# Will this change to a Trainium2 kernel pass its check?

The kernel runs 3 model parts in a row (granite350, mixerl, yuan) on the 8 cores of one Trainium2 chip. It is written with Tile and Bass and kept as a source tree under src/, which a build step joins into one file. The check builds it, runs it in the instruction-level simulator with the race detector on, and compares the outputs with a reference. The source before the change passes.

## The change

~~~diff
--- a/src/common/exchange.py
+++ b/src/common/exchange.py
@@ -22,7 +22,7 @@
             rank = core % 8
             if rank:
                 peer = get_cc_xor_peer_info(core, rank)
-                self.cc.remote_dma(out[:, rank, :], src, remote_sem=sem, pid=peer.peer_pid, routing_id=peer.peer_routing_id, dma_engine_mask=peer.peer_dma_mask)
+                self.cc.remote_dma(out[:, rank - 1, :], src, remote_sem=sem, pid=peer.peer_pid, routing_id=peer.peer_routing_id, dma_engine_mask=peer.peer_dma_mask)
             else:
                 masks = [get_cc_xor_peer_info(core + r, r).peer_dma_mask for r in range(1, 8)]
                 self.cc.wait_inc(sem, sum(bin(m).count("1") for m in masks), acquire=[out])
--- a/src/granite350/attention.py
+++ b/src/granite350/attention.py
@@ -18,34 +18,33 @@
         scores.unit(S, nc, k, 0, t)
     S.pe.wait(*st.ready[1][0])
     scores.rows(S, nc, k, 0)
-    nothing = [lambda: None]
+    nothing = lambda: None
     for kv in range(4):
-        units = [lambda t=t: scores.unit(S, nc, k, kv + 1, t) for t in scores.ORDER]
-        if kv == 0:
-            between = nothing + units + [lambda: (scores.rows(S, nc, k, 1), project(S, nc, k))]
-        elif kv == 1:
-            between = [lambda: turn(S, nc, k)] + units + [lambda: scores.rows(S, nc, k, 2)]
-        elif kv == 2:
-            between = units + nothing + [lambda: scores.rows(S, nc, k, 3)]
-        else:
-            between = nothing + [lambda: flip(S, nc, k, 0)] + 4 * nothing
+        u = [lambda t=t: scores.unit(S, nc, k, kv + 1, t) for t in scores.ORDER]
+        rows = lambda: scores.rows(S, nc, k, kv + 1)
+        between = [
+            [nothing, lambda: project(S, nc, k), u[0], u[1], lambda: (u[2](), u[3]()), rows],
+            [lambda: turn(S, nc, k), u[0], u[1], u[2], u[3], rows],
+            [u[0], u[1], u[2], u[3], rows, nothing],
+            [nothing, lambda: flip(S, nc, k, 0), nothing, nothing, nothing, nothing],
+        ][kv]
         probs.head(S, nc, k, kv, between)
     nc.scalar.preload_act_table(ACT.Silu)
     S.leave(S.pe, m.hT, k.stream.tiles["w_q1"], m.kall, m.kT, m.qT, m.mrow, m.vx, m.qr, m.mixN, c.ident, c.mask, c.maskT, c.zeros, *m.p)
-    S.leave(S.act, m.kT, m.qT, *m.p)
-    S.leave(S.dve, m.kT, m.qT, m.mrow, m.mixN, m.mixT, m.small, m.rope_a, m.rope_b, k.cos, k.sin)
-    S.leave(S.pool, m.qr, m.rope_a, m.rope_b)
+    S.leave(S.act, m.kT, m.qT, m.q2, m.small, *m.p)
+    S.leave(S.dve, m.kT, m.qT, m.mrow, m.mixN, m.mixT, m.small)
+    S.leave(S.pool, m.qr, m.q2, m.rope_a, m.rope_b, k.cos, k.sin)
 def project(S, nc, k):
     st = k.attn
-    S.pe.wait(S.dve, st.max_done[6])
-    st.rotated = query.second(S, nc, k, 1)
-    st.bank1 = S.dve.n
+    S.pe.wait(S.dve, st.max_done[3])
+    st.bank3, st.rotated = query.second(S, nc, k, 3)
+    st.ready[1].append(st.bank3)
 def turn(S, nc, k):
     st = k.attn
     S.pe.wait(S.dve, st.max_done[7])
     marks = keys.turn(S, nc, k, 1, 0)
     marks += [query.turn(S, nc, k, kv, kv, st.rotated) for kv in (2, 3)]
-    st.ready[2] = st.ready[3] = [*marks, (S.dve, st.bank1)]
+    st.ready[2] = st.ready[3] = marks
 def flip(S, nc, k, kp):
     m, c, st = k.g, k.consts, k.attn
     S.pe.wait(S.dve, st.max_done[15])
--- a/src/granite350/plan.py
+++ b/src/granite350/plan.py
@@ -32,8 +32,9 @@
         hid=[at("mixN", f"hid{i}", [128, 512], at=1024 * i) for i in range(2)],
         junk=at("qT", "junk", [128, 1024]),
         part=at("part", "part", [128, 1024]),
-        xr=ar.place("g_xr", [128, 1026], BF, RECV + 36352),
-        got=ar.place("g_got", [128, 1024], BF, RECV + 36352 + 2080),
+        q2=at("xo", "q2", [128, 512], F32),
+        xr=ar.place("g_xr", [128, 1026], BF, RECV + 36928),
+        got=ar.place("g_got", [128, 1024], BF, RECV + 36928 + 2080),
         kall=ar.place("g_kall", [128, 8, 256], BF, RECV),
         vall=ar.place("g_vall", [128, 8, 256], BF, RECV + 4096),
     )
--- a/src/granite350/query.py
+++ b/src/granite350/query.py
@@ -1,6 +1,6 @@
 from src.common import transpose, warm
 from src.common.matmul import accumulate
-from src.common.types import BF
+from src.common.types import ACT, ALU, BF
 from src.granite350 import rope
 def first(S, nc, k):
     m, ar = k.g, k.arena
@@ -14,9 +14,15 @@
     S.leave(S.dve, m.rope_a, m.rope_b, m.qr, m.qT, m.small, k.cos, k.sin, ar.pairs[0], ar.pairs[3])
     S.leave(S.act, m.qT, ar.pairs[3])
 def second(S, nc, k, bank):
-    S.dve.wait(S.pe, project(S, nc, k, 1, bank))
-    S.pool.wait(S.dve, S.dve.mark(products(nc, k, 1, bank)))
-    return S.pool, S.pool.mark(combine(nc.gpsimd, k, 1))
+    m = k.g
+    S.act.wait(S.pe, project(S, nc, k, 1, bank))
+    emptied = S.act.mark(nc.scalar.activation(m.q2[:], k.arena.bank(bank), ACT.Copy, scale=k.r1))
+    S.pool.wait(S.act, emptied)
+    q, half = m.q2[:].rearrange("p (h e) -> p h e", e=32), slice(512, 1024)
+    for out, table in ((m.rope_a, k.cos), (m.rope_b, k.sin)):
+        last = nc.gpsimd.tensor_tensor(out[:, half].rearrange("p (h e) -> p h e", e=32), q, table[:].unsqueeze(1).broadcast_to((128, 16, 32)), op=ALU.mult)
+    S.pool.settle(last)
+    return (S.act, emptied), (S.pool, S.pool.mark(combine(nc.gpsimd, k, 1)))
 def project(S, nc, k, n, bank):
     wq = k.stream.tiles[f"w_q{n}"]
     return accumulate(S, nc, k.arena.bank(bank), [(k.g.hT[:, i, :], wq[:, i, :]) for i in range(8)])
--- a/src/mixerl/channels.py
+++ b/src/mixerl/channels.py
@@ -1,18 +1,18 @@
 from src.common import norms, transpose
 from src.common.matmul import accumulate
-from src.common.types import ACT, BF
+from src.common.types import ACT, BF, F32
 from src.mixerl import config as C
 NORM_BANKS = (4, 5, 0)
 def norm(S, nc, k, tiles):
     m, c, ar = k.m, k.consts, k.arena
     stats = {j: m.small[:, 16 * j : 16 * j + 16] for j in tiles}
-    power = {}
     for j in tiles:
-        S.pool.wait(S.dve, norms.mean_var(S, nc, m.x2full[:, :, j, :], stats[j]))
-        power[j] = norms.rsqrt(S, nc, stats[j][:, 13:14], stats[j][:, 13:14], 1.0, C.EPS, c.half[:])
+        last = nc.vector.bn_aggr(stats[j][:, 12:14], m.x2full[:, :, 384 + 12 * j : 396 + 12 * j].bitcast(F32))
+    S.pool.wait(S.dve, S.dve.mark(last))
+    var = m.small[:, 16 * tiles[0] : 16 * tiles[-1] + 16].rearrange("p (j s) -> p j s", s=16)[:, :, 13]
+    S.dve.wait(S.pool, norms.rsqrt(S, nc, var, var, 1.0, C.EPS, c.half[:].broadcast_to((128, len(tiles)))))
     for j in tiles:
-        S.dve.wait(S.pool, power[j])
-        h = S.dve.mark(norms.apply(nc, m.hj[j][:].rearrange("p (c f) -> p c f", c=8), m.x2full[:, :, j, :], stats[j]))
+        h = S.dve.mark(norms.apply(nc, m.hj[j][:].rearrange("p (c f) -> p c f", c=8), m.x2full[:, :, 128 * j : 128 * j + 128], stats[j]))
         S.pe.wait(S.dve, h)
         out = ar.bank(NORM_BANKS[j]).bitcast(BF)
         cols = m.hj[j][:].rearrange("p (q i) -> p i q", i=8)
--- a/src/mixerl/plan.py
+++ b/src/mixerl/plan.py
@@ -11,7 +11,7 @@
         hj=[at("kT", f"hj{i}", [128, 1024], at=2048 * i) for i in range(3)],
         hT=at("qT", "hT", [128, 8, 384], wide=True),
         gc=at("vx", "gc", [128, 4, 384]),
-        x2b=at("vx", "x2b", [128, 3, 128], at=3072),
+        x2b=at("vx", "x2b", [128, 420], at=3072),
         part=[at("rope_a", "part0", [128, 8, 2, 128]), at("hT", "part1", [128, 8, 1, 128])],
         gt=at("mixT", "gt", [128, 4, 128]),
         x2=at("part", "x2", [128, 3, 128], F32),
@@ -20,16 +20,20 @@
         b_up=at("small2", "b_up", [128, 4], F32, 256),
         xt=recv(8192, "xt", [128, 3, 128]),
         ht=recv(8960, "ht", [128, 3, 128]),
-        x2full=recv(9728, "x2full", [128, 8, 3, 128]),
-        got=[recv(15872, "got0", [128, 8, 2, 128]), recv(19968, "got1", [128, 8, 1, 128])],
-        y1=[recv(22016, "y1a", [128, 8, 2, 128]), recv(26112, "y1b", [128, 8, 1, 128])],
+        x2full=recv(9728, "x2full", [128, 8, 420]),
+        got=[recv(16448, "got0", [128, 8, 2, 128]), recv(20544, "got1", [128, 8, 1, 128])],
+        y1=[recv(22592, "y1a", [128, 8, 2, 128]), recv(26688, "y1b", [128, 8, 1, 128])],
     )
-def loads(stream, w):
+def loads(stream, w, *names):
     tok = [
         (w["w_tu0"].rearrange("(k p) n -> p k n", p=128), lambda t: t[:, 0:1536].rearrange("p (k n) -> p k n", k=3)),
         (w["w_td0"].rearrange("(k p) n -> p k n", p=128), lambda t: t[:, 1536:3072].rearrange("p (k n) -> p k n", k=4)),
     ]
-    stream.add("m_tok", [128, 3072], tok)
-    stream.add("m_up", [128, 8, 512], [(w["w_c0up"].rearrange("(p k) n -> p k n", p=128), lambda t: t[:])])
-    stream.add("m_down", [128, 4, 1024], [(w["w_c0down"].rearrange("(k p) n -> p k n", p=128), lambda t: t[:])])
+    every = {
+        "m_tok": ([128, 3072], tok),
+        "m_up": ([128, 8, 512], [(w["w_c0up"].rearrange("(p k) n -> p k n", p=128), lambda t: t[:])]),
+        "m_down": ([128, 4, 1024], [(w["w_c0down"].rearrange("(k p) n -> p k n", p=128), lambda t: t[:])]),
+    }
+    for name in names:
+        stream.add(name, *every[name])
 
--- a/src/mixerl/tokens.py
+++ b/src/mixerl/tokens.py
@@ -1,4 +1,4 @@
-from src.common.types import ACT, ALU
+from src.common.types import ACT, ALU, F32
 def run(S, nc, k):
     m, ar = k.m, k.arena
     for vec, op in ((k.g_t, ALU.mult), (k.b_t, ALU.add)):
@@ -22,7 +22,10 @@
                 done.append(S.pe.mark(last))
     for j in range(3):
         S.dve.wait(S.pe, done[j])
-        last = nc.vector.scalar_tensor_tensor(m.x2b[:, j, :], ar.bank(4 + j)[:, 0:128], k.b_td[:, j : j + 1], m.xt[:, j, :], op0=ALU.add, op1=ALU.add)
+        last = nc.vector.scalar_tensor_tensor(m.x2b[:, 128 * j : 128 * j + 128], ar.bank(4 + j)[:, 0:128], k.b_td[:, j : j + 1], m.xt[:, j, :], op0=ALU.add, op1=ALU.add)
+    S.dve.settle(last)
+    for j in range(3):
+        last = nc.vector.bn_stats(m.x2b[:, 384 + 12 * j : 396 + 12 * j].bitcast(F32), m.x2b[:, 128 * j : 128 * j + 128])
     S.dve.mark(last)
     S.leave(S.dve, m.x2b)
     for j in range(3):
--- a/src/schedule.py
+++ b/src/schedule.py
@@ -7,7 +7,7 @@
 from src.common.section import Beats
 from src.common.stream import Stream
 from src.common import warm
-from src.common.types import BF
+from src.common.types import BF, I32
 from src.granite350 import attention, front, mixout, mlp, query
 from src.granite350 import config as granite_config
 from src.granite350 import plan as granite_plan
@@ -41,8 +41,10 @@
     k.stream = Stream(ar, tc)
     granite_plan.loads(k.stream, k.w)
     yuan_plan.loads_in(k.stream, yw, range(0, 2))
-    mixer_plan.loads(k.stream, mw)
-    yuan_plan.loads_in(k.stream, yw, range(2, 8))
+    mixer_plan.loads(k.stream, mw, "m_tok", "m_up")
+    yuan_plan.loads_in(k.stream, yw, range(2, 6))
+    mixer_plan.loads(k.stream, mw, "m_down")
+    yuan_plan.loads_in(k.stream, yw, range(6, 8))
     yuan_plan.loads_down(k.stream, yw)
     k.beats = Beats(tc)
     k.sems = {n: tc.alloc_semaphore(f"in_{n}") for n in ("x", "cos", "sin", "gains", "late", "rows", *k.rows)}
@@ -72,14 +74,13 @@
             mixout.run(S, nc, k)
             mlp.own(S, nc, k)
         ex.pair(g.xr[:], g.xo[:])
-        k.stream.batch("y_in3", behind=(g.xr,), sent=(g.xo,))
+        k.stream.batch("y_in5", behind=(g.xr,), sent=(g.xo,))
         with k.beats.section("granite_other") as S:
             mlp.carry(k)
             S.act.wait(S.dve, c.turn_rows(S, nc, k.arena.bank(3)))
             mlp.hidden(S, nc, k, 1, lambda: yuan_fold.run(S, nc, k, (0, 1)))
             mlp.down(S, nc, k, lambda: yuan_fold.run(S, nc, k, (2, 3)))
         ex.pair(g.got[:], g.part[:])
-        k.stream.batch("y_in7")
         with k.beats.section("granite_rest") as S:
             mlp.rest(S, nc, k)
         with k.beats.section("granite_output") as S:
@@ -95,8 +96,8 @@
         fold(k, 4, 5)
         with k.beats.section("mixer_tokens") as S:
             tokens.run(S, nc, k)
-        ex.send(m.x2full[:].rearrange("p c j f -> p c (j f)"), m.x2b[:].rearrange("p j f -> p (j f)"), repeat="R p f -> S p R f")
-        fold(k, 5, 7)
+        ex.send(m.x2full[:].bitcast(I32), m.x2b[:].bitcast(I32), repeat="R p f -> S p R f")
+        fold(k, 5, 6)
         waiting(k, 6, 60)
         k.stream.batch("y_down2", behind=(m.x2full,), sent=(m.x2b,))
         with k.beats.section("mixer_channels") as S:
@@ -104,7 +105,7 @@
         ex.send(flat(m.got[0]), flat(m.part[0], True), rearrange="R p (S f) -> S p R f")
         with k.beats.section("mixer_second_up") as S:
             channels.second_up(S, nc, k)
-        fold(k, 7, 8)
+        fold(k, 6, 8)
         waiting(k, 6, 40)
         with k.beats.section("mixer_output0") as S:
             output.run(S, nc, k, 0)
@@ -116,16 +117,17 @@
         with k.beats.section("yuan_hidden") as S:
             yuan_norm.turn(S, nc, k)
             hidden.run(S, nc, k)
+            hidden.down(S, nc, k, 0)
         ex.gather(y.y0[:], g.y0[:])
+        for t in range(2):
+            nc.sync.dma_start(out=y.res[:, t, :], in_=m.y1[0][:, bass.ds((k.pid_sp % 4) * 2, 2), t, :])
+        ex.send(y.got[0][:], y.part[0][:], rearrange="R p (S f) -> S p R f")
         with k.beats.section("mixer_output1") as S:
             output.run(S, nc, k, 1)
         ex.send(flat(m.y1[1]), m.y1o[1][:].rearrange("p j f -> p (j f)"), repeat="R p f -> S p R f")
-        for t in range(2):
-            nc.sync.dma_start(out=y.res[:, t, :], in_=m.y1[0][:, bass.ds((k.pid_sp % 4) * 2, 2), t, :])
-        for t in range(2):
-            with k.beats.section(f"yuan_down{t}") as S:
-                hidden.down(S, nc, k, t)
-            ex.send(y.got[t][:], y.part[t][:], rearrange="R p (S f) -> S p R f")
+        with k.beats.section("yuan_down1") as S:
+            hidden.down(S, nc, k, 1)
+        ex.send(y.got[1][:], y.part[1][:], rearrange="R p (S f) -> S p R f")
         for t in range(2):
             with k.beats.section(f"yuan_output{t}") as S:
                 yuan_output.run(S, nc, k, t)
@@ -150,12 +152,12 @@
     for j in range(8):
         rows = outs[0][128 * j : 128 * j + 128, :].rearrange("(c i) d -> i c d", c=8)
         nc.sync.dma_start(out=rows[:, 0, :], in_=g.y0[16 * j : 16 * j + 16, :])
-        nc.sync.dma_start(out=rows[:, 1:8, :], in_=y.y0[16 * j : 16 * j + 16, 1:8, :])
+        nc.sync.dma_start(out=rows[:, 1:8, :], in_=y.y0[16 * j : 16 * j + 16])
     for j in range(3):
         dst = outs[1][128 * j : 128 * j + 128, :].rearrange("p (c f) -> p c f", c=8)
         nc.sync.dma_start(out=dst, in_=m.y1[j // 2][:, :, j % 2, :])
     for t in range(2):
         dst = outs[2][128 * t : 128 * t + 128, :].rearrange("p (c f) -> p c f", c=8)
         nc.sync.dma_start(out=dst[:, 0, :], in_=y.out[t][:])
-        nc.sync.dma_start(out=dst[:, 1:8, :], in_=y.y2[t][:, 1:8, :])
+        nc.sync.dma_start(out=dst[:, 1:8, :], in_=y.y2[t][:])
 
--- a/src/yuan/hidden.py
+++ b/src/yuan/hidden.py
@@ -4,27 +4,32 @@
 from src.yuan import norm
 def run(S, nc, k):
     m, ar = k.y, k.arena
-    k.hid_done = []
+    k.hid_done, marks = [], []
     w = [k.stream.tiles[f"y_in{i}"] for i in range(8)]
     for mark in k.yT_ready:
         S.pe.wait(*mark)
+    def products(b):
+        a, n = C.HID[b]
+        if b >= 2:
+            S.pe.wait(S.dve, k.hid_done[b - 2])
+        outs = [ar.bank(2 * (b % 2) + q)[0:n, 0:256] for q in range(2)]
+        marks.append([accumulate(S, nc, out, [(w[i][:, q, a : a + n], m.yT[:, i, :]) for i in range(8)]) for q, out in enumerate(outs)])
+    products(0)
+    products(1)
+    norm.factors(S, nc, k)
+    S.dve.wait(S.act, k.rb_ready)
     for b, (a, n) in enumerate(C.HID):
         gate, up = (ar.bank(2 * (b % 2) + q)[0:n, 0:256] for q in range(2))
         tg, tu, sg = (x[b % 2][0:n, :] for x in (m.tg, m.tu, m.sg))
-        if b >= 2:
-            S.pe.wait(S.dve, k.hid_done[b - 2])
-        marks = [accumulate(S, nc, out, [(w[i][:, q, a : a + n], m.yT[:, i, :]) for i in range(8)]) for q, out in enumerate((gate, up))]
-        if b == 0:
-            norm.factors(S, nc, k)
-            S.dve.wait(S.act, k.rb_ready)
-        S.dve.wait(S.pe, marks[0])
-        g = S.dve.mark(nc.vector.tensor_tensor(tg, gate, m.rb[0:n, :], op=ALU.mult))
-        S.act.wait(S.dve, g)
+        S.dve.wait(S.pe, marks[b][0])
+        S.act.wait(S.dve, S.dve.mark(nc.vector.tensor_tensor(tg, gate, m.rb[0:n, :], op=ALU.mult)))
         s = S.act.mark(nc.scalar.activation(sg, tg, ACT.Silu))
-        S.dve.wait(S.pe, marks[1])
+        S.dve.wait(S.pe, marks[b][1])
         S.dve.settle(nc.vector.tensor_tensor(tu, up, m.rb[0:n, :], op=ALU.mult))
         S.dve.wait(S.act, s)
         k.hid_done.append(S.dve.mark(nc.vector.tensor_tensor(m.hid[0:n, b, :], tu, sg, op=ALU.mult)))
+        if b + 2 < len(C.HID):
+            products(b + 2)
     S.leave(S.pe, m.yT, *w, *ar.pairs[0:2])
     S.leave(S.act, *m.sg, *m.tg)
     S.leave(S.dve, m.rb, m.hid, *m.tg, *m.tu, *m.sg, *ar.pairs[0:2])
@@ -35,6 +40,8 @@
         pairs = []
         for b, (a, n) in enumerate(C.HID):
             w = k.stream.tiles[f"y_down{b // 2}"]
+            if t == 0:
+                S.pe.wait(S.dve, k.hid_done[b])
             pairs.append((m.hid[0:n, b, 128 * t : 128 * t + 128], w[0:n, b % 2, 512 * q : 512 * q + 512]))
         p = accumulate(S, nc, bank, pairs)
         line, copy = ((S.act, nc.scalar.copy), (S.dve, nc.vector.tensor_copy))[q % 2]
--- a/src/yuan/norm.py
+++ b/src/yuan/norm.py
@@ -1,5 +1,5 @@
 from src.common import norms, transpose
-from src.common.types import BF
+from src.common.types import ALU, BF
 from src.yuan import config as C
 def turn(S, nc, k):
     m, c, ar = k.y, k.consts, k.arena
@@ -13,9 +13,9 @@
         line, copy = ((S.act, nc.scalar.copy), (S.dve, nc.vector.tensor_copy))[h]
         line.wait(S.pe, p)
         k.yT_ready.append((line, line.mark(copy(m.yT[:, 4 * h : 4 * h + 4, :].rearrange("p i t -> p (i t)"), bank))))
-    for t in range(2):
-        ss = norms.square_sum(S, nc, m.junk[t][:].rearrange("p (c f) -> p c f", c=8), y1[:, :, t, :], m.small[:, t : t + 1])
-    S.pool.wait(S.act, ss)
+    rows = [(m.junk[t][:].rearrange("p (c f) -> p c f", c=8), y1[:, :, t, :], m.small[:, t : t + 1]) for t in range(2)]
+    S.pool.wait(S.act, norms.square_sum(S, nc, *rows[0]))
+    S.pool.wait(S.dve, S.dve.mark(nc.vector.tensor_tensor_reduce(rows[1][0], rows[1][1], rows[1][1], 1.0, 0.0, ALU.mult, ALU.add, rows[1][2])))
     k.r_ready = norms.rsqrt(S, nc, m.small[:, 2:4], m.small[:, 0:2], 1 / C.HALF, C.EPS, c.half[:].broadcast_to((128, 2)))
 def factors(S, nc, k):
     m, c, ar = k.y, k.consts, k.arena
@@ -29,7 +29,7 @@
     S.act.wait(S.pe, S.pe.mark(p))
     k.rb_ready = S.act.mark(nc.scalar.copy(m.rb[:], out))
     S.leave(S.pe, k.m.y1[0], m.rt, c.ident, c.ident32, *ar.pairs[2:4])
-    S.leave(S.act, k.m.y1[0], m.yT, *m.junk, m.small, m.rb, *ar.pairs[2:4])
-    S.leave(S.dve, m.yT, m.rt, m.small, ar.pairs[2])
+    S.leave(S.act, k.m.y1[0], m.yT, m.junk[0], m.small, m.rb, *ar.pairs[2:4])
+    S.leave(S.dve, k.m.y1[0], m.junk[1], m.yT, m.rt, m.small, ar.pairs[2])
     S.leave(S.pool, m.small, c.half)
 
--- a/src/yuan/plan.py
+++ b/src/yuan/plan.py
@@ -20,9 +20,9 @@
         res=at("hT", "res", [128, 2, 256]),
         out=[at("kr", "out0", [128, 256]), at("v", "out1", [128, 256])],
         small=at("small", "small", [128, 8], F32),
-        got=[recv(28160 + 4096 * i, f"got{i}", [128, 8, 256]) for i in range(2)],
-        y0=recv(36352, "y0all", [128, 8, 1024]),
-        y2=[recv(4096 * i, f"y2all{i}", [128, 8, 256]) for i in range(2)],
+        got=[recv(28736 + 4096 * i, f"got{i}", [128, 8, 256]) for i in range(2)],
+        y0=recv(36928, "y0all", [128, 7, 1024]),
+        y2=[recv(4096 * i, f"y2all{i}", [128, 7, 256]) for i in range(2)],
     )
 def loads_in(stream, w, blocks):
     for i in blocks:
~~~

## Review

The diff reorders the weight streams, shrinks gather outputs from eight to seven slots and moves several receive offsets. The order of sections, batches and exchanges decides most of these points. Which batches, sends and folds surround the moved calls in src/schedule.py, and what guards each of them there?

~~~text
$ cat -n src/schedule.py | sed -n '26,105p'
26	    k.w = {n.removeprefix("granite350_"): v for n, v in ins.items() if n.startswith("granite350_")}
27	    mw = {n.removeprefix("mixerl_"): v for n, v in ins.items() if n.startswith("mixerl_")}
28	    yw = {n.removeprefix("yuan_"): v for n, v in ins.items() if n.startswith("yuan_")}
29	    k.pid_sp, k.pid_pool = nc.sync.partition_id(), nc.gpsimd.partition_id()
30	    k.g, k.m, k.y = granite_plan.tensors(ar), mixer_plan.tensors(ar), yuan_plan.tensors(ar)
31	    region = Region(ar, CONST, RECV)
32	    k.consts = c = Consts(region, granite_config.BIG)
33	    k.cos, k.sin = region("cos", [128, 32], BF, 2), region("sin", [128, 32], BF, 2)
34	    k.g_t, k.b_t, k.b_dn = (region(n, [128, 128], BF, 2) for n in ("g_t", "b_t", "b_dn"))
35	    k.b_c16 = region("b_c16", [128, 8], BF, 2)
36	    k.rows = {"g_t": (k.g_t, mw["g_t0"]), "b_t": (k.b_t, mw["b_t0"]), "b_dn": (k.b_dn, mw["b_c0down"])}
37	    k.g_a, k.g_m = (c.gain(k.w[n], granite_plan.ORDER) for n in ("g_a", "g_m"))
38	    k.g_c, k.b_c = (c.gain(mw[n], "(p k) -> p k") for n in ("g_c0", "b_c0"))
39	    k.b_tu, k.b_td, k.b_up, k.g_y = (c.turned(v) for v in (mw["b_tu0"], mw["b_td0"], mw["b_c0up"], yw["g_m"]))
40	    k.ss1, k.r1, k.ss2, k.r2 = (k.g.small[:, i : i + 1] for i in range(4))
41	    k.stream = Stream(ar, tc)
42	    granite_plan.loads(k.stream, k.w)
43	    yuan_plan.loads_in(k.stream, yw, range(0, 2))
44	    mixer_plan.loads(k.stream, mw)
45	    yuan_plan.loads_in(k.stream, yw, range(2, 8))
46	    yuan_plan.loads_down(k.stream, yw)
47	    k.beats = Beats(tc)
48	    k.sems = {n: tc.alloc_semaphore(f"in_{n}") for n in ("x", "cos", "sin", "gains", "late", "rows", *k.rows)}
49	    return k
50	def run(tc, ins, outs):
51	    nc = tc.nc
52	    with ExitStack() as stack:
53	        k = setup(tc, ins, stack)
54	        g, m, y, c = k.g, k.m, k.y, k.consts
55	        buffers = [g.kall, g.vall, g.xr, g.got, m.xt, m.ht, m.x2full, *m.got, *m.y1, *y.got, y.y0, *y.y2]
56	        stack.enter_context(tc.manual_schedule())
57	        ex = Exchange(tc, stack, buffers, 16)
58	        gains = [(eng, c.gains[i], k.sems[n], list(c.gain_loads(2 * i, 2 * i + 2))) for i, (eng, n) in enumerate(((nc.scalar, "gains"), (nc.sync, "late")))]
59	        rows = (nc.sync, c.raw, k.sems["rows"], list(c.row_loads()))
60	        own = [(nc.sync, tile, k.sems[n], [(tile[:], src[:].unsqueeze(0).broadcast_to((128, 128)))]) for n, (tile, src) in k.rows.items()]
61	        cos, sin = (front.own_rows(k, n, t) for n, t in (("cos", k.cos), ("sin", k.sin)))
62	        k.stream.batch(gains[0], front.own_rows(k, "x", g.x), "wkv", cos, sin, "w_q0")
63	        with k.beats.section("granite_front") as S:
64	            front.run(S, nc, k)
65	        ex.send(g.kall[:], g.kr[:], repeat="R (j i) f -> S (R i) j f", sizes={"i": 16})
66	        ex.send(g.vall[:], g.v[:], repeat="R (j i) f -> S (R i) j f", sizes={"i": 16})
67	        with k.beats.section("granite_query") as S:
68	            query.first(S, nc, k)
69	        k.stream.batch("w_q1", "w_o1", gains[1], rows, *own, "y_in1", behind=(g.kall, g.vall), sent=(g.kr, g.v))
70	        with k.beats.section("granite_own") as S:
71	            attention.run(S, nc, k)
72	            mixout.run(S, nc, k)
73	            mlp.own(S, nc, k)
74	        ex.pair(g.xr[:], g.xo[:])
75	        k.stream.batch("y_in3", behind=(g.xr,), sent=(g.xo,))
76	        with k.beats.section("granite_other") as S:
77	            mlp.carry(k)
78	            S.act.wait(S.dve, c.turn_rows(S, nc, k.arena.bank(3)))
79	            mlp.hidden(S, nc, k, 1, lambda: yuan_fold.run(S, nc, k, (0, 1)))
80	            mlp.down(S, nc, k, lambda: yuan_fold.run(S, nc, k, (2, 3)))
81	        ex.pair(g.got[:], g.part[:])
82	        k.stream.batch("y_in7")
83	        with k.beats.section("granite_rest") as S:
84	            mlp.rest(S, nc, k)
85	        with k.beats.section("granite_output") as S:
86	            mlp.output(S, nc, k)
87	        early = slice(0, granite_config.EARLY)
88	        ex.send(m.xt[:], g.y0[early, :], rearrange="R (j i) (S f) -> S (R i) j f", sizes={"i": 16})
89	        with k.beats.section("mixer_hand") as S:
90	            hand.run(S, nc, k)
91	        ex.send(m.ht[:], m.hn[early, :], rearrange="R (j i) (S f) -> S (R i) j f", sizes={"i": 16})
92	        with k.beats.section("mixer_wait") as S:
93	            mixer_fold.run(S, nc, k)
94	            between(S, nc, k)
95	        fold(k, 4, 5)
96	        with k.beats.section("mixer_tokens") as S:
97	            tokens.run(S, nc, k)
98	        ex.send(m.x2full[:].rearrange("p c j f -> p c (j f)"), m.x2b[:].rearrange("p j f -> p (j f)"), repeat="R p f -> S p R f")
99	        fold(k, 5, 7)
100	        waiting(k, 6, 60)
101	        k.stream.batch("y_down2", behind=(m.x2full,), sent=(m.x2b,))
102	        with k.beats.section("mixer_channels") as S:
103	            channels.first(S, nc, k)
104	        ex.send(flat(m.got[0]), flat(m.part[0], True), rearrange="R p (S f) -> S p R f")
105	        with k.beats.section("mixer_second_up") as S:
~~~

The lines showed Stream at 41-46, the batches at 62, 69, 75, 82 and 101, and the pair of g.xr and g.xo at 74. The change moves the names that batches end at and shrinks gathered tiles. How does src/common/exchange.py, open in the diff, count arrivals, choose slots and guard the buffers?

~~~text
$ cat -n src/common/exchange.py | sed -n '1,75p'
1	from concourse import mybir
2	from concourse.replica_groups import get_cc_xor_peer_info
3	from src.common.types import ALL, I32
4	class Exchange:
5	    def __init__(self, tc, stack, buffers, count):
6	        self.tc, self.k = tc, 0
7	        self.cc = stack.enter_context(tc.collective(replica_groups=ALL, shared_outs=[b[:] for b in buffers], sems=count))
8	    def send(self, out, src, **pattern):
9	        sem = self._next()
10	        inc = self.cc.remote_dma_broadcast_einops(out, src, remote_sem=sem, **pattern)
11	        self.cc.wait_inc(sem, inc, acquire=[out])
12	    def pair(self, out, src):
13	        sem = self._next()
14	        for arm in self.tc.SwitchCoreId([mybir.EngineType.Pool], n=128):
15	            peer = get_cc_xor_peer_info(arm.logical % 128, 1)
16	            self.cc.remote_dma(out.bitcast(I32), src.bitcast(I32), remote_sem=sem, pid=peer.peer_pid, routing_id=peer.peer_routing_id, dma_engine_mask=peer.peer_dma_mask)
17	        self.cc.wait_inc(sem, bin(peer.peer_dma_mask).count("1"), acquire=[out])
18	    def gather(self, out, src):
19	        sem = self._next()
20	        for arm in self.tc.SwitchCoreId([mybir.EngineType.Pool], n=128):
21	            core = arm.logical % 128
22	            rank = core % 8
23	            if rank:
24	                peer = get_cc_xor_peer_info(core, rank)
25	                self.cc.remote_dma(out[:, rank, :], src, remote_sem=sem, pid=peer.peer_pid, routing_id=peer.peer_routing_id, dma_engine_mask=peer.peer_dma_mask)
26	            else:
27	                masks = [get_cc_xor_peer_info(core + r, r).peer_dma_mask for r in range(1, 8)]
28	                self.cc.wait_inc(sem, sum(bin(m).count("1") for m in masks), acquire=[out])
29	    def _next(self):
30	        self.k += 1
31	        return self.cc.sems[self.k - 1]
~~~

The same lines of src/schedule.py made Stream from the arena and ended batches at names such as y_in3 and y_down2. The change reorders its adds and drops one batch. How does src/common/stream.py place each weight, free its slot and decide what a batch loads?

~~~text
$ cat -n src/common/stream.py | sed -n '1,60p'
1	from src.common.arena import SLOT, SLOTS
2	from src.common.types import BF
3	RINGS = 16
4	class Stream:
5	    def __init__(self, arena, tc):
6	        self.tc, self.nc, self.arena, self.n, self.batches = tc, tc.nc, arena, 0, 0
7	        self.sems = [tc.alloc_semaphore(f"ring{i}") for i in range(RINGS)]
8	        self.plan, self.tiles = [], {}
9	    def add(self, name, shape, parts, slot=None):
10	        self.plan.append((name, shape, parts, len(self.plan) % SLOTS if slot is None else slot))
11	    def batch(self, *items, behind=(), sent=()):
12	        self.batches += 1
13	        done = {}
14	        with self.tc.tile_critical(name=f"stream{self.batches}", done=done):
15	            if behind:
16	                self.nc.sync.keepalive_nop([self.nc.sync.lower_ap(b[:]) for b in behind])
17	                self.nc.sync.clobber_nop([self.nc.sync.lower_ap(b[:]) for b in sent])
18	            for item in items:
19	                for eng, tile, sem, copies in self._upto(item) if isinstance(item, str) else [item]:
20	                    for out, src in copies:
21	                        eng.dma_start(out=out, in_=src).then_inc(sem, 16)
22	                    done.setdefault((sem, 16 * len(copies)), []).extend([tile[:], *(b[:] for b in (*behind, *sent))])
23	                    behind = sent = ()
24	    def _upto(self, last):
25	        name = None
26	        while name != last:
27	            name, shape, parts, slot = self.plan[self.n]
28	            tile = self.tiles[name] = self.arena.place(name, shape, BF, SLOT * slot)
29	            yield self.nc.sync, tile, self.sems[self.n % RINGS], [(part(tile), src) for src, part in parts]
30	            self.n += 1
~~~

Stream.add at 9-10 gives each weight the slot len(plan) modulo SLOTS unless a slot is passed, and _upto at 24-30 loads in plan order with ring n modulo 16, so the reorder moves slots and load times; exchange 18-28 waits for the sum of the set bits in the DMA masks of the seven other ranks. Line 1 points to src/common/arena.py. What are SLOT, SLOTS and RECV there, and how does place treat bytes that are still held?

~~~text
$ cat -n src/common/arena.py | sed -n '1,60p'
1	from src.common.types import F32, U8
2	SLOT, SLOTS = 8192, 13
3	RING, CONST, RECV, WORK = 0, 106496, 110592, 163328
4	END = 212832
5	CELLS = dict(
6	    x=2048, y0=2048, hT=2048, rope_a=4096, rope_b=4096, kr=512, v=512, qr=2048, vx=4160, kT=8192, qT=4096, p=4096,
7	    mixT=2048, mixN=2048, small=512, small2=512, xs=2080, xo=2080, part=2048,
8	)
9	class Arena:
10	    def __init__(self, nc, stack):
11	        self.nc = nc
12	        self.base = -(-nc.sbuf_base // 32) * 32
13	        stack.enter_context(nc.sbuf_tensor("arena", [128, END], U8))
14	        at, self.cells = WORK, {}
15	        for name, size in CELLS.items():
16	            self.cells[name] = (at, at + size)
17	            at += size
18	        assert at <= END, at
19	        self.pairs = [nc.alloc_psum_tensor(f"pair{i}", [128, 1024], F32) for i in range(4)]
20	    def place(self, name, shape, dtype, offset):
21	        return self.nc.alloc_sbuf_tensor_at(name, list(shape), dtype, offset=self.base + offset)
22	    def cell(self, cell, name, shape, dtype, at=0, wide=False):
23	        a, b = self.cells[cell]
24	        size = 4 if dtype == F32 else 2
25	        for d in shape[1:]:
26	            size *= d
27	        assert wide or a + at + size <= b, (name, at, size)
28	        return self.place(name, shape, dtype, a + at)
29	    def bank(self, i):
30	        return self.pairs[i // 2][:, 512 * (i % 2) : 512 * (i % 2) + 512]
31	class Region:
32	    def __init__(self, arena, start, end):
33	        self.arena, self.at, self.end = arena, start, end
34	    def __call__(self, name, shape, dtype, size):
35	        n = size
36	        for d in shape[1:]:
37	            n *= d
38	        t = self.arena.place(name, shape, dtype, self.at)
39	        self.at += -(-n // 32) * 32
40	        assert self.at <= self.end, (name, self.at, self.end)
41	        return t
~~~

The stream lines showed that slot and order follow from the calls to add, and the diff places q2 at the xo area and xr at RECV plus 36928. What does src/granite350/plan.py hold for its tiles and for its own loads, and which slots are given explicitly?

~~~text
$ cat -n src/granite350/plan.py | sed -n '1,66p'
1	from types import SimpleNamespace
2	from src.common.arena import RECV
3	from src.common.types import BF, F32
4	ORDER = "(h p k) -> p h k"
5	def tensors(ar):
6	    def at(cell, name, shape, dtype=BF, at=0):
7	        return ar.cell(cell, "g_" + name, shape, dtype, at)
8	    return SimpleNamespace(
9	        x=at("x", "x", [128, 1024]),
10	        y0=at("y0", "y0", [128, 1024]),
11	        hT=at("hT", "hT", [128, 8, 128]),
12	        rope_a=at("rope_a", "rope_a", [128, 1024], F32),
13	        rope_b=at("rope_b", "rope_b", [128, 1024], F32),
14	        kr=at("kr", "kr", [128, 256]),
15	        v=at("v", "v", [128, 256]),
16	        qr=at("qr", "qr", [128, 1024]),
17	        vx=at("vx", "vx", [128, 8, 4, 65]),
18	        kT=at("kT", "kT", [128, 4, 8, 128]),
19	        qT=at("qT", "qT", [128, 4, 8, 4, 16]),
20	        p=[at("p", f"p{i}", [128, 512], at=1024 * i) for i in range(4)],
21	        mixT=at("mixT", "mixT", [128, 2, 4, 128]),
22	        mixN=at("mixN", "mixN", [128, 2, 4, 2, 64]),
23	        small=at("small", "small", [128, 64], F32),
24	        mrow=at("small", "mrow", [128, 16], at=256),
25	        junk0=at("mixT", "junk0", [128, 1024]),
26	        x1=at("rope_a", "x1", [128, 1024], F32),
27	        hidT=at("rope_b", "hidT", [128, 4, 4, 128]),
28	        x1b=at("qr", "x1b", [128, 1024]),
29	        xs=at("xs", "xs", [128, 1024]),
30	        xo=at("xo", "xo", [128, 1026]),
31	        sg=[at("p", f"sg{i}", [128, 512], F32, 2048 * i) for i in range(2)],
32	        hid=[at("mixN", f"hid{i}", [128, 512], at=1024 * i) for i in range(2)],
33	        junk=at("qT", "junk", [128, 1024]),
34	        part=at("part", "part", [128, 1024]),
35	        xr=ar.place("g_xr", [128, 1026], BF, RECV + 36352),
36	        got=ar.place("g_got", [128, 1024], BF, RECV + 36352 + 2080),
37	        kall=ar.place("g_kall", [128, 8, 256], BF, RECV),
38	        vall=ar.place("g_vall", [128, 8, 256], BF, RECV + 4096),
39	    )
40	def tile(x, t):
41	    return x.rearrange("p (h c k) -> p h k c", h=2, k=4)[:, t // 4, t % 4, :]
42	def loads(stream, w):
43	    def rows(name, h, cols=slice(0, 1024)):
44	        return w[name].rearrange("(h p k) n -> p h k n", h=2, k=4)[:, h, :, cols]
45	    kv = []
46	    for q, n in enumerate(("w_k", "w_v")):
47	        kv.append((w[n].rearrange("(h p k) n -> p h (k n)", h=2, k=4), lambda t, q=q: t[:, q].rearrange("p (h k) n -> p h (k n)", h=2)))
48	    stream.add("wkv", [128, 2, 8, 256], kv)
49	    for n in range(2):
50	        parts = [(rows("w_q", h, slice(512 * n, 512 * n + 512)), lambda t, h=h: t[:, 4 * h : 4 * h + 4, :]) for h in range(2)]
51	        stream.add(f"w_q{n}", [128, 8, 512], parts)
52	    wo = w["w_o"].rearrange("(kp kv g e) n -> kp kv e g n", kp=2, kv=2, g=4)
53	    for kp in range(2):
54	        stream.add(f"w_o{kp}", [128, 4, 1024], [(wo[kp, kv], lambda t, kv=kv: t[64 * kv : 64 * kv + 64]) for kv in range(2)])
55	    for name in ("w_gate", "w_up"):
56	        for h in range(2):
57	            stream.add(f"{name}{h}", [128, 4, 1024], [(rows(name, h), lambda t: t[:])])
58	    down = w["w_down"].rearrange("(f p k) n -> f p k n", f=2, k=4)
59	    for f in range(2):
60	        stream.add(f"w_down{f}", [128, 4, 1024], [(down[f], lambda t: t[:])])
~~~

The arena gave SLOTS 13 and RECV 110592, and granite loads take slots 0 to 10 as wkv, w_q0, w_q1, w_o0, w_o1, w_gate0 and so on. With y_in0 and y_in1 in 11 and 12, m_tok falls in 0, m_up in 1, y_in2 to y_in5 in 2 to 5 unless an explicit slot says otherwise. In src/granite350/mlp.py, called at schedule lines 73 to 80, who reads w_gate0 last and releases it, and who writes xo?

~~~text
$ cat -n src/granite350/mlp.py | sed -n '1,75p'
1	from src.common import transpose
2	from src.common.matmul import accumulate
3	from src.common.types import ACT, ALU, BF
4	from src.granite350 import config as C
5	from src.granite350.mixout import factors
6	def own(S, nc, k):
7	    m, ar = k.g, k.arena
8	    k.hid_ready, k.hidT_ready, k.flip_done, k.silu_done = {}, {}, {}, {}
9	    S.act.wait(S.pool, k.r2_ready)
10	    S.dve.wait(S.pool, k.r2_ready)
11	    hidden(S, nc, k, 0, ready=k.x1T_ready)
12	    S.leave(S.pe, m.xs, *[k.stream.tiles[f"{w}{h}"] for w in ("w_gate", "w_up") for h in range(2)], *ar.pairs)
13	    S.leave(S.dve, m.small, *m.hid, *m.sg, *ar.pairs)
14	    S.leave(S.act, m.small, *m.sg, *ar.pairs)
15	def carry(k):
16	    k.hid_ready = dict.fromkeys(k.hid_ready, 0)
17	    k.silu_done = dict.fromkeys(k.silu_done, 0)
18	def hidden(S, nc, k, b, fill=None, ready=(0, 0)):
19	    m = k.g
20	    rows, factor = ((m.xs, k.r2), (m.xr, factors(m.xr)))[b]
21	    for q, name in enumerate(("w_gate", "w_up")):
22	        marks = _products(S, nc, k, b, q, name, rows[:, 0:1024].rearrange("p (k t) -> p k t", k=8), ready)
23	        if b:
24	            S.leave(S.pe, *[k.stream.tiles[f"{name}{h}"] for h in range(2)])
25	        for n in range(2):
26	            (_silu, _product)[q](S, nc, k, 2 * b + n, marks[n], factor)
27	        if (b, q) == (1, 0):
28	            flip(S, nc, k, 0)
29	            flip(S, nc, k, 1)
30	            fill()
31	def _products(S, nc, k, b, q, name, rows, ready):
32	    marks = []
33	    for h in range(2):
34	        w = k.stream.tiles[f"{name}{h}"]
35	        S.pe.wait(S.dve, ready[h])
36	        for n in range(2):
37	            out = k.arena.bank(4 * b + 2 * q + n)
38	            marks.append(accumulate(S, nc, out, [(rows[:, 4 * h + i, :], w[:, i, 512 * n : 512 * n + 512]) for i in range(4)], first=h == 0, last=h == 1))
39	    return marks[2:]
40	def _silu(S, nc, k, f, mark, factor):
41	    m = k.g
42	    S.act.wait(S.pe, mark)
43	    S.act.wait(S.dve, k.hid_ready.get(f - 2, 0))
44	    bank = k.arena.bank(4 * (f // 2) + f % 2)
45	    k.silu_done[f] = S.act.mark(nc.scalar.activation(m.sg[f % 2][:], bank, ACT.Silu, scale=factor))
46	def _product(S, nc, k, f, mark, factor):
47	    m = k.g
48	    S.dve.wait(S.pe, mark)
49	    S.dve.wait(S.act, k.silu_done[f])
50	    S.dve.wait(S.pe, k.flip_done.get(f - 2, 0))
51	    bank = k.arena.bank(4 * (f // 2) + 2 + f % 2)
52	    k.hid_ready[f] = S.dve.mark(nc.vector.scalar_tensor_tensor(m.hid[f % 2][:], bank, factor, m.sg[f % 2][:], op0=ALU.mult, op1=ALU.mult))
53	def flip(S, nc, k, f):
54	    m, c = k.g, k.consts
55	    out = k.arena.bank(f).bitcast(BF)
56	    S.pe.wait(S.dve, k.hid_ready[f])
57	    S.pe.wait(S.act, k.silu_done[f])
58	    units = m.hid[f % 2][:].rearrange("p (c i) -> p i c", i=4)
59	    k.flip_done[f] = transpose.blocks(S, nc, c.ident, [out[:, 128 * i : 128 * i + 128] for i in range(4)], [units[:, i, :] for i in range(4)])
60	    line, copy = ((S.act, nc.scalar.copy), (S.dve, nc.vector.tensor_copy))[f % 2]
61	    line.wait(S.pe, k.flip_done[f])
62	    k.hidT_ready[f] = (line, line.mark(copy(m.hidT[:, f].rearrange("p k t -> p (k t)"), out[:, 0:512])))
63	def _down(S, nc, k, b, n):
64	    m = k.g
65	    for f in range(2):
66	        w = k.stream.tiles[f"w_down{f}"]
67	        S.pe.wait(*k.hidT_ready[2 * b + f])
68	        pairs = [(m.hidT[:, 2 * b + f, i, :], w[:, i, 512 * n : 512 * n + 512]) for i in range(4)]
69	        mark = accumulate(S, nc, k.arena.bank(4 + 2 * b + n), pairs, first=f == 0, last=f == 1)
70	    return mark
71	def down(S, nc, k, fill):
72	    m, ar = k.g, k.arena
73	    S.pe.wait(S.act, k.silu_done[3])
74	    own = _down(S, nc, k, 0, 0)
75	    flip(S, nc, k, 2)
~~~

It did for w_gate0: hidden with b=1 at mlp.py 18-24 reads it and leaves it in granite_other, after the batch at schedule 75; xo's writer did not appear. Ungiven slots would put y_in5 over w_gate0 there. Which add calls in src pass an explicit slot, and who writes xo, whose cell q2 takes in the diff?

~~~text
$ grep -rnE 'stream\.add\(|slot|\bxo\b|loads_down|loads_in' src
src/schedule.py:43:    yuan_plan.loads_in(k.stream, yw, range(0, 2))
src/schedule.py:45:    yuan_plan.loads_in(k.stream, yw, range(2, 8))
src/schedule.py:46:    yuan_plan.loads_down(k.stream, yw)
src/schedule.py:74:        ex.pair(g.xr[:], g.xo[:])
src/schedule.py:75:        k.stream.batch("y_in3", behind=(g.xr,), sent=(g.xo,))
src/common/arena.py:7:    mixT=2048, mixN=2048, small=512, small2=512, xs=2080, xo=2080, part=2048,
src/common/stream.py:9:    def add(self, name, shape, parts, slot=None):
src/common/stream.py:10:        self.plan.append((name, shape, parts, len(self.plan) % SLOTS if slot is None else slot))
src/common/stream.py:27:            name, shape, parts, slot = self.plan[self.n]
src/common/stream.py:28:            tile = self.tiles[name] = self.arena.place(name, shape, BF, SLOT * slot)
src/granite350/mixout.py:44:    nc.gpsimd.tensor_copy(m.xo[:, 0:1024], m.xs[:])
src/granite350/mixout.py:46:    S.pool.mark(nc.gpsimd.tensor_copy(factors(m.xo), k.r2))
src/granite350/mixout.py:50:    S.leave(S.pool, m.xs, m.xo, m.small, c.half)
src/granite350/plan.py:30:        xo=at("xo", "xo", [128, 1026]),
src/granite350/plan.py:48:    stream.add("wkv", [128, 2, 8, 256], kv)
src/granite350/plan.py:51:        stream.add(f"w_q{n}", [128, 8, 512], parts)
src/granite350/plan.py:54:        stream.add(f"w_o{kp}", [128, 4, 1024], [(wo[kp, kv], lambda t, kv=kv: t[64 * kv : 64 * kv + 64]) for kv in range(2)])
src/granite350/plan.py:57:            stream.add(f"{name}{h}", [128, 4, 1024], [(rows(name, h), lambda t: t[:])])
src/granite350/plan.py:60:        stream.add(f"w_down{f}", [128, 4, 1024], [(down[f], lambda t: t[:])])
src/mixerl/plan.py:32:    stream.add("m_tok", [128, 3072], tok)
src/mixerl/plan.py:33:    stream.add("m_up", [128, 8, 512], [(w["w_c0up"].rearrange("(p k) n -> p k n", p=128), lambda t: t[:])])
src/mixerl/plan.py:34:    stream.add("m_down", [128, 4, 1024], [(w["w_c0down"].rearrange("(k p) n -> p k n", p=128), lambda t: t[:])])
src/yuan/plan.py:14:        junk=[at("xs", "junk0", [128, 1024]), at("xo", "junk1", [128, 1024])],
src/yuan/plan.py:27:def loads_in(stream, w, blocks):
src/yuan/plan.py:34:        stream.add(f"y_in{i}", [128, 4, C.OWN], parts)
src/yuan/plan.py:35:def loads_down(stream, w):
src/yuan/plan.py:41:        stream.add(f"y_down{i}", [128, 2, C.DIM], parts, slot=0 if i == 2 else None)
~~~

y_down2 at src/yuan/plan.py:41 alone passes a slot, and the printed writers of xo are the Pool copies at mixout 44 and 46; the old batch at schedule 75 lists xo under sent. So y_in5, plan index 18 in the changed order, takes slot 5 of w_gate0 before granite_other. How does Beats.section in src/common/section.py, imported by the schedule hunk, record reads, waits and leave, and order a section after a batch?

~~~text
$ cat -n src/common/section.py | sed -n '1,80p'
1	class Line:
2	    def __init__(self, eng, sem):
3	        self.eng, self.sem, self.n, self.met = eng, sem, 0, {}
4	    def mark(self, inst):
5	        inst.then_inc(self.sem, 1)
6	        self.n += 1
7	        return self.n
8	    def settle(self, inst):
9	        self.wait(self, self.mark(inst))
10	        return self.n
11	    def wait(self, line, n):
12	        if n > self.met.get(line, 0):
13	            self.eng.wait_ge(line.sem, n)
14	            self.met[line] = n
15	class Section:
16	    def __init__(self, tc, sems, name):
17	        self.tc, self.name, self.done = tc, name, {}
18	        nc = tc.nc
19	        self.pe, self.act, self.dve, self.pool = (Line(e, s) for e, s in zip((nc.tensor, nc.scalar, nc.vector, nc.gpsimd), sems))
20	    def __enter__(self):
21	        self.body = self.tc.tile_critical(name=self.name, done=self.done)
22	        self.body.__enter__()
23	        return self
24	    def __exit__(self, *exc):
25	        for line in (self.pe, self.act, self.dve, self.pool):
26	            if line.n:
27	                self.done.setdefault((line.sem, line.n), [])
28	        return self.body.__exit__(*exc)
29	    def leave(self, line, *tensors):
30	        if line.n:
31	            self.done.setdefault((line.sem, line.n), []).extend(t[:] for t in tensors)
32	class Beats:
33	    def __init__(self, tc):
34	        self.tc, self.k = tc, 0
35	        self.sets = [[tc.alloc_semaphore(f"{e}{i}") for e in ("pe", "act", "dve", "pool")] for i in range(2)]
36	    def section(self, name):
37	        self.k += 1
38	        return Section(self.tc, self.sets[self.k % 2], name)
~~~

Section.leave at section.py 29-31 only fills the done map of one tile_critical, so a section declares releases and not early claims; that leaves the order between the y_in5 load and the later w_gate0 reads to Tile. What do the libraries and their stubs say of tile_critical, of tensors placed by alloc_sbuf_tensor_at over others, and of stale reads?

~~~text
$ grep -rnE 'def (tile_critical|alloc_sbuf_tensor_at|keepalive_nop|clobber_nop|manual_schedule)|overwritten by|stale|other tensor|another tensor|overlapping tensor|uninitiali[sz]ed read' lib/concourse
(library or docs, not printed)
~~~

The grep pointed to lib/concourse/tile_rust.pyi at 667 and 849, and to bass_interp_rust.pyi at 462, where the simulator can raise for bytes that belong to another tensor. What does the text of tile_critical, starting at 849, promise on program order between two criticals that touch overlapping memory?

~~~text
$ cat -n lib/concourse/tile_rust.pyi | sed -n '845,922p'
(library or docs, not printed)
~~~

The stub gives only the signature of tile_critical with its done map, so those lines did not show the order between criticals. What do the pages in docs state about tile_critical, done, alloc_sbuf_tensor_at and manual_schedule when a placed tensor lies over one that a later critical still reads?

~~~text
$ grep -rnE 'tile_critical|alloc_sbuf_tensor_at|manual_schedule|another tensor|program order.*(wait|overlap|write)|\bdone=' docs
(library or docs, not printed)
~~~

For sections with done=, the Tile page, programming-models/02-tile.md line 154, takes tensors that alloc_sbuf_tensor_at put on shared bytes under different names as aliases; outside a section's body and at its edges their uses are ordered as if they overlapped in a single tensor, so y_in5 then w_gate0 likely stays in written order. The earlier grep pointed to bass_interp_rust.pyi:462. Does the simulator default there raise for a w_gate0 read of bytes that y_in5 has written?

~~~text
$ cat -n lib/concourse/bass_interp_rust.pyi | sed -n '440,485p'
(library or docs, not printed)
~~~

The stub at 461-463 shows it does by default: with check_uninitialized_reads on, reading bytes that are unwritten or were written through a different tensor raises. The slot arithmetic is 11 granite loads, y_in0, y_in1, m_tok, m_up, then y_in2 to y_in5 at plan indices 15 to 18; 18 minus 13 is slot 5, where w_gate0 lies. What does the check report, and at which line?

## Verdict

1. The change moves m_down behind y_in5 and lets the batch at schedule.py:75 end at y_in5 instead of y_in3.
2. Without an explicit slot, a weight's slot is its plan index modulo 13 (stream.py:10, arena.py:2). Granite fills 0 to 10 (granite350/plan.py:48-60), with w_gate0 at 5; y_in0 and y_in1 take 11 and 12. Before, y_in3 had index 17, slot 4, and slot 5 was refilled by the batch at line 82, after granite_other. Now y_in5 has index 18, slot 5, and loads at line 75.
3. granite_other comes later (76-80) and mlp.hidden with b=1 reads w_gate0 (mlp.py:21-24, 34-38). mlp.own also leaves w_gate0 (line 12), so the load has a finished release to wait for. By the alias rule for done= sections the load, written first, likely comes before the section's reads, so no cycle or race is expected: the section likely waits for the load and then reads y_in5's bytes as w_gate0. With its default check on, the simulator raises for such bytes. This risk weighs most and fires.
4. Receive offsets close: x2full 9728+8*420*2=16448; got0 +4096=20544; got1 +2048=22592; y1a +4096=26688; y1b +2048=28736; two y.got +8192=36928; y0 +14336=51264, below 163328-110592=52736.
5. gather's rank-1 matches seven slots and full-width output copies.
6. Open, weighed less: q2 in xo's cell and bank 3 against scores; the mixer statistics; the reordered yuan waits.

Forecast: bad read.

## The check

~~~text
tile_stack_granite350_mixerl_yuan.py: 37 modules, 1298 lines
E   concourse.bass_interp.WorkerFailure: Worker process crashed during simulation: 2 (exit code 1), 3 (exit code 1), 6 (exit code 1)
E   Worker 2 raised RuntimeError: Attempt to read data for sbuf tensor timed_kernel/w_gate0_398 (id: 110) accessed memory that's potentially conflicting with
E     - timed_kernel/y_in5_1124 (debug: Some(OpDebugInfo(OpDebugInfoData { op_name: None, tensorizer_id: None, filename: Some("tile_stack_granite350_mixerl_yuan.py"), lineno: Some(30), bass_funcname: Some("common_arena__Arena.place"), kernel_name: Some("test_tile_stack_granite350_mixerl_yuan:timed_kernel"), 
E    [len(self.mem_ids) = 129]
E   caused by RuntimeError: in instruction I-1143: OpDebugInfo(OpDebugInfoData { op_name: None, tensorizer_id: None, filename: Some("tile_stack_granite350_mixerl_yuan.py"), lineno: Some(314), bass_funcname: Some("common_matmul__accumulate"), kernel_name: Some("test_tile_stack_granite350_mixerl_yuan:timed_kernel"), 
E   (The other workers' errors are in this exception's `raised`, and on stderr.)
1 failed
~~~

## Finding the cause

The check answered: a read of w_gate0_398 in accumulate, instruction I-1143, found bytes of y_in5_1124. One cure to try is to load y_in5 after granite_other, yet before its first reader. Which lines of src read the y_in tiles by name, define fold, or release w_gate, and what arguments does each fold take?

~~~text
$ grep -rnE 'y_in|def fold|fold\(k|yuan_fold|w_gate|m_down|stream\.batch|def waiting' src
src/main.py:5:        "granite350_w_gate": (None, "hbm"), "granite350_w_up": (None, "hbm"), "granite350_w_down": ("hbm", None),
src/main.py:8:        "yuan_w_gate": (None, ALL8), "yuan_w_up": (None, ALL8), "yuan_w_down": (ALL8, None),
src/schedule.py:17:from src.yuan import fold as yuan_fold
src/schedule.py:46:    mixer_plan.loads(k.stream, mw, "m_down")
src/schedule.py:64:        k.stream.batch(gains[0], front.own_rows(k, "x", g.x), "wkv", cos, sin, "w_q0")
src/schedule.py:71:        k.stream.batch("w_q1", "w_o1", gains[1], rows, *own, "y_in1", behind=(g.kall, g.vall), sent=(g.kr, g.v))
src/schedule.py:77:        k.stream.batch("y_in5", behind=(g.xr,), sent=(g.xo,))
src/schedule.py:81:            mlp.hidden(S, nc, k, 1, lambda: yuan_fold.run(S, nc, k, (0, 1)))
src/schedule.py:82:            mlp.down(S, nc, k, lambda: yuan_fold.run(S, nc, k, (2, 3)))
src/schedule.py:96:        fold(k, 4, 5)
src/schedule.py:100:        fold(k, 5, 6)
src/schedule.py:102:        k.stream.batch("y_down2", behind=(m.x2full,), sent=(m.x2b,))
src/schedule.py:108:        fold(k, 6, 8)
src/schedule.py:142:def waiting(k, bank, count):
src/schedule.py:145:def fold(k, a, b):
src/schedule.py:146:    with k.beats.section(f"yuan_fold{a}") as S:
src/schedule.py:147:        yuan_fold.run(S, k.nc, k, range(a, b))
src/granite350/mlp.py:12:    S.leave(S.pe, m.xs, *[k.stream.tiles[f"{w}{h}"] for w in ("w_gate", "w_up") for h in range(2)], *ar.pairs)
src/granite350/mlp.py:21:    for q, name in enumerate(("w_gate", "w_up")):
src/granite350/plan.py:56:    for name in ("w_gate", "w_up"):
src/mixerl/plan.py:35:        "m_down": ([128, 4, 1024], [(w["w_c0down"].rearrange("(k p) n -> p k n", p=128), lambda t: t[:])]),
src/mixerl/channels.py:37:    w = k.stream.tiles["m_down"]
src/mixerl/channels.py:56:    S.leave(S.pe, m.hT, m.gc, c.ident, k.stream.tiles["m_up"], k.stream.tiles["m_down"], *ar.pairs, *m.hj)
src/mixerl/channels.py:71:    S.leave(S.pe, m.gc, k.stream.tiles["m_down"], ar.pairs[2])
src/yuan/plan.py:31:            for q, name in enumerate(("w_gate", "w_up")):
src/yuan/plan.py:34:        stream.add(f"y_in{i}", [128, 4, C.OWN], parts)
src/yuan/fold.py:4:        w = k.stream.tiles[f"y_in{i}"]
src/yuan/hidden.py:8:    w = [k.stream.tiles[f"y_in{i}"] for i in range(8)]
~~~

The check named slot 5's two owners, and line 95 of schedule.py, printed before the change, called fold with 4 and 5 between mixer_wait and mixer_tokens. The end of the batch that loads y_in5 must precede the fold that reads it. What range does fold cover in the changed src/schedule.py, and what now stands between granite_other and that fold?

~~~text
$ cat -n src/schedule.py | sed -n '72,151p'
72	        with k.beats.section("granite_own") as S:
73	            attention.run(S, nc, k)
74	            mixout.run(S, nc, k)
75	            mlp.own(S, nc, k)
76	        ex.pair(g.xr[:], g.xo[:])
77	        k.stream.batch("y_in5", behind=(g.xr,), sent=(g.xo,))
78	        with k.beats.section("granite_other") as S:
79	            mlp.carry(k)
80	            S.act.wait(S.dve, c.turn_rows(S, nc, k.arena.bank(3)))
81	            mlp.hidden(S, nc, k, 1, lambda: yuan_fold.run(S, nc, k, (0, 1)))
82	            mlp.down(S, nc, k, lambda: yuan_fold.run(S, nc, k, (2, 3)))
83	        ex.pair(g.got[:], g.part[:])
84	        with k.beats.section("granite_rest") as S:
85	            mlp.rest(S, nc, k)
86	        with k.beats.section("granite_output") as S:
87	            mlp.output(S, nc, k)
88	        early = slice(0, granite_config.EARLY)
89	        ex.send(m.xt[:], g.y0[early, :], rearrange="R (j i) (S f) -> S (R i) j f", sizes={"i": 16})
90	        with k.beats.section("mixer_hand") as S:
91	            hand.run(S, nc, k)
92	        ex.send(m.ht[:], m.hn[early, :], rearrange="R (j i) (S f) -> S (R i) j f", sizes={"i": 16})
93	        with k.beats.section("mixer_wait") as S:
94	            mixer_fold.run(S, nc, k)
95	            between(S, nc, k)
96	        fold(k, 4, 5)
97	        with k.beats.section("mixer_tokens") as S:
98	            tokens.run(S, nc, k)
99	        ex.send(m.x2full[:].bitcast(I32), m.x2b[:].bitcast(I32), repeat="R p f -> S p R f")
100	        fold(k, 5, 6)
101	        waiting(k, 6, 60)
102	        k.stream.batch("y_down2", behind=(m.x2full,), sent=(m.x2b,))
103	        with k.beats.section("mixer_channels") as S:
104	            channels.first(S, nc, k)
105	        ex.send(flat(m.got[0]), flat(m.part[0], True), rearrange="R p (S f) -> S p R f")
106	        with k.beats.section("mixer_second_up") as S:
107	            channels.second_up(S, nc, k)
108	        fold(k, 6, 8)
109	        waiting(k, 6, 40)
110	        with k.beats.section("mixer_output0") as S:
111	            output.run(S, nc, k, 0)
112	        ex.send(flat(m.y1[0]), m.y1o[0][:].rearrange("p j f -> p (j f)"), repeat="R p f -> S p R f")
113	        with k.beats.section("mixer_second_down") as S:
114	            channels.second_down(S, nc, k)
115	        ex.send(flat(m.got[1]), flat(m.part[1], True), rearrange="R p (S f) -> S p R f")
116	        waiting(k, 7, 24)
117	        with k.beats.section("yuan_hidden") as S:
118	            yuan_norm.turn(S, nc, k)
119	            hidden.run(S, nc, k)
120	            hidden.down(S, nc, k, 0)
121	        ex.gather(y.y0[:], g.y0[:])
122	        for t in range(2):
123	            nc.sync.dma_start(out=y.res[:, t, :], in_=m.y1[0][:, bass.ds((k.pid_sp % 4) * 2, 2), t, :])
124	        ex.send(y.got[0][:], y.part[0][:], rearrange="R p (S f) -> S p R f")
125	        with k.beats.section("mixer_output1") as S:
126	            output.run(S, nc, k, 1)
127	        ex.send(flat(m.y1[1]), m.y1o[1][:].rearrange("p j f -> p (j f)"), repeat="R p f -> S p R f")
128	        with k.beats.section("yuan_down1") as S:
129	            hidden.down(S, nc, k, 1)
130	        ex.send(y.got[1][:], y.part[1][:], rearrange="R p (S f) -> S p R f")
131	        for t in range(2):
132	            with k.beats.section(f"yuan_output{t}") as S:
133	                yuan_output.run(S, nc, k, t)
134	            ex.gather(y.y2[t][:], y.out[t][:])
135	        with tc.If(k.pid_sp == 0):
136	            store(nc, k, outs)
137	def between(S, nc, k):
138	    c = k.consts
139	    S.pool.mark(nc.gpsimd.tensor_copy(c.ident32[:], c.ident[:]))
140	    S.leave(S.pool, c.ident, c.ident32)
141	    warm.beat(S, nc, k, 6, 16)
142	def waiting(k, bank, count):
143	    with k.beats.section(f"warm{k.beats.k}") as S:
144	        warm.beat(S, k.nc, k, bank, count)
145	def fold(k, a, b):
146	    with k.beats.section(f"yuan_fold{a}") as S:
147	        yuan_fold.run(S, k.nc, k, range(a, b))
148	def flat(tile, whole=False):
149	    return tile[:].rearrange("p c j f -> p (c j f)" if whole else "p c j f -> p c (j f)")
150	def store(nc, k, outs):
151	    g, m, y = k.g, k.m, k.y
~~~

The printed lines answer it: fold at 145-147 takes range(a, b), so fold(k, 5, 6) at line 100 reads y_in5, while fold(k, 4, 5) at line 96 reads y_in4. Batch line 102 comes after both. Does loading y_in5 between granite_other and line 96 let the changed kernel pass, or does another fault show?

The message names w_gate0_398, read in accumulate by I-1143, with bytes last written as y_in5_1124. With m_down moved behind y_in5, the plan holds wkv to w_down1 at 0-10, y_in0 and y_in1 at 11-12, m_tok and m_up at 13-14, y_in2 to y_in5 at 15-18. Index 18 modulo 13 is slot 5, as is w_gate0's index 5. The batch at src/schedule.py:77 loads up to y_in5 before granite_other, where mlp.hidden with b=1 (line 81, mlp.py:21-24) still reads w_gate0. The load is written first, so by the alias rule for done= sections it likely precedes that read. The edit that made this batch end at y_in5 set it off; index 17, slot 4, is the last slot free there.

~~~diff
--- a/src/schedule.py
+++ b/src/schedule.py
@@ -74,13 +74,14 @@
             mixout.run(S, nc, k)
             mlp.own(S, nc, k)
         ex.pair(g.xr[:], g.xo[:])
-        k.stream.batch("y_in5", behind=(g.xr,), sent=(g.xo,))
+        k.stream.batch("y_in4", behind=(g.xr,), sent=(g.xo,))
         with k.beats.section("granite_other") as S:
             mlp.carry(k)
             S.act.wait(S.dve, c.turn_rows(S, nc, k.arena.bank(3)))
             mlp.hidden(S, nc, k, 1, lambda: yuan_fold.run(S, nc, k, (0, 1)))
             mlp.down(S, nc, k, lambda: yuan_fold.run(S, nc, k, (2, 3)))
         ex.pair(g.got[:], g.part[:])
+        k.stream.batch("y_in5")
         with k.beats.section("granite_rest") as S:
             mlp.rest(S, nc, k)
         with k.beats.section("granite_output") as S:
~~~

The kernel likely passes: y_in5 then loads after granite_other has released w_gate0 and before fold(k, 5, 6) reads it. m_down, y_in6 and y_in7 stay in the y_down2 batch. The parts left open could still fail, which is less likely.

~~~text
tile_stack_granite350_mixerl_yuan.py: 37 modules, 1299 lines
Relative error of output 0 in the simulator: 1.540e-03
Relative error of output 1 in the simulator: 3.784e-03
Relative error of output 2 in the simulator: 4.885e-03
1 passed
~~~

The fix was run again with one part left out at a time (lines of the changed kernel):
- src/schedule.py:77: needed; without it: E   IndexError: list index out of range
- src/schedule.py:84: needed; without it: E   KeyError: 'y_in5'

## Why

In src/common/stream.py a weight added without a slot gets its plan index modulo 13. The change ended the batch before granite_other in src/schedule.py at y_in5, index 18, hence slot 5, where w_gate0 lies. In granite_other mlp.hidden with b=1 still reads w_gate0, and the check stopped on a w_gate0 read in accumulate that met y_in5's bytes. Ending that batch at y_in4 (slot 4) and loading y_in5 after granite_other passed. The runs with one part of the fix left out stopped on an IndexError and a KeyError and do not isolate the overwrite further.

To carry away: in these runs, refilling w_gate0's slot before granite_other failed, while the source before the change and the version that passed, which both refill it in a batch after that section, held.

Read before the verdict: src/schedule.py:26-105, src/common/exchange.py:1-75, src/common/stream.py:1-60, src/common/arena.py:1-60, src/granite350/plan.py:1-66, src/granite350/mlp.py:1-75, src/common/section.py:1-80, lib/concourse/tile_rust.pyi:845-922, lib/concourse/bass_interp_rust.pyi:440-485.
